# Will this change to a Trainium2 kernel pass its check?

The kernel runs 3 model parts in a row (bertl, mixerl, mpt1b) on the 8 cores of one Trainium2 chip. It is written with Tile and Bass and kept as a source tree under src/, which a build step joins into one file. The check builds it, runs it in the instruction-level simulator with the race detector on, and compares the outputs with a reference. The source before the change passes.

## The change

~~~diff
--- a/src/bertl/attention.py
+++ b/src/bertl/attention.py
@@ -12,14 +12,15 @@
     s.dve.wait(k.free[7])
 def idle(k, n, bank):
     a = k.a
-    rhs = a["ones"][:].unsqueeze(1).broadcast_to([128, 2, 128])
+    rhs = a["ones"][:].unsqueeze(1).broadcast_to([128, 4, 128])
     for _ in range(n):
-        k.nc.tensor.matmul(a.bank(bank)[:, :256].rearrange("p (a b) -> p a b", a=2), lhsT=a["ones"][:], rhs=rhs, start=True, stop=True)
+        k.nc.tensor.matmul(a.bank(bank).rearrange("p (a b) -> p a b", a=4), lhsT=a["ones"][:], rhs=rhs, start=True, stop=True)
 def project(k):
     flips = lambda tiles, dve: chain(*(inproj.flip_tile(k, j, dve) for j in tiles))
+    idle(k, 5, 6)
     for j in range(3):
         run(inproj.flip_tile(k, j))
-        idle(k, 3 if j < 2 else 0, 6)
+        idle(k, 2, 6)
     columns(k)
     for c0, t0, n in ((0, 0, 2), (320, 2, 3)):
         for w in ("wq", "wk"):
@@ -50,7 +51,7 @@
             run(own, 1 if i in (7, 12) else 0)
             if i == 9:
                 s.pe.wait(k.free[5])
-                idle(k, 6, 5)
+                idle(k, 3, 5)
         s.makes(s.dve.last(), a["mixA"])
         k.max_banks = (6, 7, 0, 1, 2, 3, 4, 5, 0, 1)
         run(scores.maxima(k, 1, 1, 4))
--- a/src/schedule.py
+++ b/src/schedule.py
@@ -61,10 +61,8 @@
         first = link.gather(a["allxA0"][:], a["x1TA"][:, 0], "R p k t -> S p R k t", hold=None)
         link.scatter(a["recvB"][:], a["mixB"][:], "R p S t -> S p R t")
         k.nc.scalar.preload_act_table_set("gelu_apprx_tanh_and_others")
-        consts.columns(k, "vecs1", "cols1", 6)
-        consts.selectors(k)
         residual.keep(k, "A")
-        warm(k, 20, 0)
+        warm(k, 12, 0)
         link.landed(first)
         link.gather(a["allxA1"][:], a["x1TA"][:, 1], "R p k t -> S p R k t", hold=True)
         for m in range(3):
@@ -82,6 +80,8 @@
             if j == 1:
                 outproj.flip_b(k)
                 link.gather(a["allxB"][:], a["x1TB"][:], "R p k t -> S p R k t")
+                consts.columns(k, "vecs1", "cols1", 6)
+                consts.selectors(k)
                 residual.keep(k, "B")
             down(k, "wd", f"hidA{j // 3}", j % 3, f"part{j}")
             send_part(k, link, f"rp{j}", f"part{j}")
~~~

## Review

The diff moves consts.columns for vecs1 and consts.selectors from before residual.keep A to the j == 1 branch of a later loop in src/schedule.py. Which calls lie around both positions, and which lie between them?

~~~text
$ cat -n src/schedule.py | sed -n '40,112p'
40	        first_link(k)
41	        second_link(k)
42	        third_link(k)
43	        fourth_link(k)
44	def up(k, w, x, hid, m, layer):
45	    k.stream.drip()
46	    cols, col = ("cols0", bertl.COL["b_up"]) if layer == "bertl" else ("cols1", mixerl.COL["b_c0up"])
47	    mlp.up(k, k.a[w], k.a[x], k.a[hid], m, k.a[cols], col)
48	def down(k, w, hid, j, part):
49	    k.stream.drip()
50	    mlp.down(k, k.a[w], k.a[hid], j, k.a[part])
51	def send_part(k, link, dst, src):
52	    link.scatter(k.a[dst][:], k.a[src][:], "R (S q) n -> S (R q) n", S=8)
53	def first_link(k):
54	    a = k.a
55	    with Link(k, "attention", 4, [a[n][:] for n in ("recvA", "recvB", "allxA0", "allxA1")]) as link:
56	        group_a(k)
57	        link.scatter(a["recvA"][:], a["mixA"][:], "R p S t -> S p R t")
58	        warm(k, 8, 3)
59	        outproj.project_a(k)
60	        group_b(k, lambda k: outproj.flip(k, "A"))
61	        first = link.gather(a["allxA0"][:], a["x1TA"][:, 0], "R p k t -> S p R k t", hold=None)
62	        link.scatter(a["recvB"][:], a["mixB"][:], "R p S t -> S p R t")
63	        k.nc.scalar.preload_act_table_set("gelu_apprx_tanh_and_others")
64	        consts.columns(k, "vecs1", "cols1", 6)
65	        consts.selectors(k)
66	        residual.keep(k, "A")
67	        warm(k, 20, 0)
68	        link.landed(first)
69	        link.gather(a["allxA1"][:], a["x1TA"][:, 1], "R p k t -> S p R k t", hold=True)
70	        for m in range(3):
71	            up(k, "wu", "allxA0", "hidA0", m, "bertl")
72	        outproj.project_b(k)
73	        up(k, "wu", "allxA0", "hidA0", 3, "bertl")
74	def second_link(k):
75	    a = k.a
76	    outs = [a[n][:] for n in ("allxB", *(f"rp{j}" for j in range(6)), "ht", "ot")]
77	    with Link(k, "tokens", 10, [*outs, k.every[0][0:768, :]]) as link:
78	        mpt1b_loads.up(k)
79	        for j in range(6):
80	            for m in range(2 * j, 2 * j + 2) if j < 2 else ():
81	                up(k, "wu", "allxA1", "hidA1", m, "bertl")
82	            if j == 1:
83	                outproj.flip_b(k)
84	                link.gather(a["allxB"][:], a["x1TB"][:], "R p k t -> S p R k t")
85	                residual.keep(k, "B")
86	            down(k, "wd", f"hidA{j // 3}", j % 3, f"part{j}")
87	            send_part(k, link, f"rp{j}", f"part{j}")
88	        up(k, "wu", "allxB", "hidB", 0, "bertl")
89	        for tiles in ([0, 1, 2, 3], [4], [5]):
90	            secondnorm.add_up(k, "A", tiles)
91	        secondnorm.second_norm(k, "A")
92	        tokennorm.norm(k)
93	        link.scatter(a["ht"][:], a["h"][:], "R (j q) (S c) -> S (R q) j c", S=8, q=16)
94	        for m in range(1, 4):
95	            up(k, "wu", "allxB", "hidB", m, "bertl")
96	        warm(k, 4, 0)
97	        for j in (6, 7):
98	            down(k, "wd", "hidB", j - 6, f"part{j}")
99	        warm(k, 7, 0)
100	        tokenmix.up(k)
101	        tokenmix.down(k)
102	        link.scatter(a["ot"][:], a["o2"][:], "R (S q) j c -> S (j q) (R c)", hold=True, S=8, q=16)
103	        for j in (8, 9):
104	            down(k, "wd", "hidB", j - 6, f"part{j}")
105	        warm(k, 10, 0)
106	        channelnorm.norm(k)
107	        rows_out(k, link, 0, 0, 6, a["y0A"][:])
108	def third_link(k):
109	    a = k.a
110	    outs = ("alln0", "alln1", *(f"mrp{j}" for j in range(6)), *(f"rp{j}" for j in range(6, 10)), "palln")
111	    with Link(k, "channels", 13, [a[n][:] for n in outs]) as link:
112	        channelnorm.flip(k)
~~~

Between the two positions stand residual.keep A, warm, link.landed, a gather, four up calls, outproj.project_b, and in second_link mpt1b_loads.up, four more up calls, a down call, a send_part, outproj.flip_b and the allxB gather; whether one reads cols1 is not shown. Following consts.columns and consts.selectors from the diff: which tiles, banks and engines do they use, and what do they wait on?

~~~text
$ cat -n src/common/consts.py | sed -n '1,60p'
1	from src.common.ctx import ALU, AX
2	from src.common.section import Section
3	def matrices(k):
4	    nc, a = k.nc, k.a
5	    with Section(k, "matrices") as s:
6	        z = s.pool.mark(nc.gpsimd.memset(a["ident"][:], 0.0))
7	        s.pool.wait(z)
8	        i = s.pool.mark(nc.gpsimd.affine_select(
9	            out=a["ident"][:], in_=a["ident"][:], compare_op=ALU.not_equal, fill=1.0, base=0, pattern=[[-1, 128]], channel_multiplier=1,
10	        ))
11	        s.pool.wait(i)
12	        s.ends(i, a["ident"])
13	        s.ends(s.pool.mark(nc.gpsimd.memset(a["bv"][:], 0.0)), a["bv"])
14	        s.ends(s.dve.mark(nc.vector.memset(a["ones"][:], 1.0)), a["ones"])
15	        s.ends(s.dve.mark(nc.vector.memset(a["v"][:], 1.0)), a["v"])
16	def other_heads(k):
17	    nc, a, m = k.nc, k.a, None
18	    with Section(k, "other_heads") as s:
19	        for name, rows, value in (("q0", slice(64, 128), 0.0), ("q1", slice(0, 64), 0.0), ("k0", slice(64, 128), 1.0), ("k1", slice(0, 64), 1.0), ("nm", slice(0, 128), 0.0)):
20	            s.pool.wait(m)
21	            m = s.pool.mark(nc.gpsimd.memset(a[name][rows], value))
22	            s.ends(m, a[name])
23	def selectors(k):
24	    nc, a = k.nc, k.a
25	    with Section(k, "selectors") as s:
26	        nc.vector.memset(a["selA"][:], 0.0)
27	        z = s.dve.mark(nc.vector.memset(a["selB"][:], 0.0))
28	        with nc.allow_low_precision("sums of one 1.0"):
29	            r = s.dve.mark(nc.vector.tensor_reduce(out=a["s16"][:], in_=a["ident"][:].rearrange("p (r q) -> p q r", q=16), axis=AX.X, op=ALU.add))
30	        s.dve.wait(r, z)
31	        for name, tiles in (("selA", 6), ("selB", 4)):
32	            for j in range(tiles):
33	                m = s.dve.mark(nc.vector.tensor_copy(out=a[name][:, j, 16 * j : 16 * j + 16], in_=a["s16"][:]))
34	        s.ends(m, *(a[n] for n in ("ident", "s16", "selA", "selB")))
35	def columns(k, vecs, cols, bank):
36	    nc, a = k.nc, k.a
37	    at = a[vecs].shape[0]
38	    with Section(k, "columns") as s:
39	        out = a.bank(bank)[:, :at]
40	        m = s.pe.mark(nc.tensor.matmul(out, lhsT=a[vecs][:], rhs=a["ident"][:at, :at], start=True, stop=True))
41	        s.dve.wait(m)
42	        m = s.dve.mark(nc.vector.tensor_copy(out=a[cols][:], in_=out))
43	        s.ends(m, a[vecs], a[cols], a["ident"], a.pairs[bank // 2])
~~~

src/common/consts.py shows columns writing bank 6 by a tensor matmul, copying to cols1 on the vector engine, reading vecs1 and ident, and ending pairs[3]; selectors writes selA, selB and s16 on the vector engine. From these names: where are these tiles placed, and which lines name them or cols1 again?

~~~text
$ grep -rnE '"?(selA|selB|s16|cols1|vecs1|vecs0)"|"ident"|"sel|pairs|"nm"|"v"\]|"x1TB"' src
src/mpt1b/norm.py:16:            bank = a.pairs[2][:, half, :256]
src/mpt1b/norm.py:19:                mm = nc.tensor.matmul(bank[:, n * 64 : (n + 1) * 64], lhsT=a["pn"][:64, f : f + 128], rhs=a["ident"][:64, :64], start=True, stop=True)
src/mpt1b/norm.py:27:            s.ends(e, a.pairs[2])
src/mpt1b/norm.py:28:        s.ends(full, a["pn"], a["ident"])
src/mpt1b/fold.py:8:    g0, g1 = (a["cols1"][:, COL["g_m"] + j : COL["g_m"] + j + 1] for j in (f, f + 8))
src/mpt1b/fold.py:13:        s.ends(m, w, tmp, a["cols1"])
src/mpt1b/finish.py:8:            odd = a["ident"][:64, 32 * g : 32 * g + 32].rearrange("p (x two) -> p x two", two=2)[:, :, 1]
src/mpt1b/finish.py:10:                c, bank = slice(512 * n, 512 * n + 512), a.pairs[2][:16, n, :]
src/mpt1b/finish.py:15:        s.ends(full, a["ident"], a["y1"])
src/mpt1b/finish.py:16:        s.ends(e, a["odd"], a.pairs[2])
src/mpt1b/finish.py:22:        full = s.pe.mark(nc.tensor.matmul(bank, lhsT=a["s16"][:], rhs=a[f"prp{i}"][:], start=True, stop=True))
src/mpt1b/finish.py:26:        s.ends(full, a["s16"], a[f"prp{i}"])
src/mpt1b/finish.py:27:        s.ends(e, a[f"y2_{i}"], a["odd"], a.pairs[2 + i % 4 // 2])
src/bertl/secondnorm.py:10:            bank = a.pairs[SUMS][:rows, n, :]
src/bertl/secondnorm.py:13:                mm = nc.tensor.matmul(bank, lhsT=a["sel" + g][:, j - tiles[0], :], rhs=rhs, start=j == tiles[0], stop=j == tiles[-1])
src/bertl/secondnorm.py:15:        s.ends(m, a.pairs[SUMS], a["sel" + g], *(a[f"rp{j}"] for j in js))
src/bertl/secondnorm.py:25:            m = s.dve.mark(nc.vector.tensor_tensor(out=x, in0=a.pairs[SUMS][:rows, n, :], in1=x, op=ALU.add))
src/bertl/secondnorm.py:27:        s.ends(m, a.pairs[SUMS])
src/bertl/inproj.py:14:            mm = nc.tensor.matmul(bank[:, n * 128 : (n + 1) * 128], lhsT=x[:, f::8], rhs=a["ident"][:], start=True, stop=True)
src/bertl/inproj.py:65:    dst = a["v"][:, 5 * b + t0 : 5 * b + t0 + n, :].rearrange("p t (x e) -> p t x e", x=4)[:, :, 0:4:3, :]
src/bertl/probs.py:15:        mm = nc.tensor.matmul(a.pairs[i][:, h, :w], lhsT=a[f"k{h}"][:, keys], rhs=a[f"q{h}"][:, cols], start=True, stop=True)
src/bertl/probs.py:17:    e = s.act.mark(nc.scalar.activation(out=a[f"p{slot}"][:, :, :w], in_=a.pairs[i][:, :, :w], func=ACT.Exp, scale=0.125))
src/bertl/probs.py:26:        lhsT = a["v"][:, 5 * b + r, 128 * h : 128 * h + 128]
src/bertl/plan.py:31:    "nm": (174080, (128, 10, 128), BF, 0, 1),
src/bertl/plan.py:41:    "x1TB": (202240, (128, 8, 64), BF, 2, 2),
src/bertl/outproj.py:12:        bank = a.pairs[pair][:rows, n, :]
src/bertl/outproj.py:26:        m = s.dve.mark(nc.vector.tensor_tensor(out=a[sn][:rows, c], in0=a.pairs[pair][:rows, n, :], in1=a["xb" + g][:, c], op=ALU.add))
src/bertl/outproj.py:43:        s.ends(m, a.pairs[pair], a["cols0"])
src/bertl/outproj.py:44:    s.ends(s.pe.last(), a["nrm" + g], a["ident"])
src/bertl/outproj.py:49:        s.ends(k.free[2], a["q0"], a["q1"], a.pairs[1])
src/bertl/outproj.py:50:        s.ends(s.pe.last(), a["nm"], a["ident"])
src/bertl/outproj.py:52:        s.ends(m, a["nrmA"], a.pairs[ROWS["A"][3]])
src/bertl/outproj.py:57:        s.ends(m, a["nrmB"], a.pairs[ROWS["B"][3]])
src/bertl/attention.py:9:    s.dve.wait(s.pe.mark(nc.tensor.matmul(out, lhsT=a["vecs0"][:], rhs=a["ident"][:22, :22], start=True, stop=True)))
src/bertl/attention.py:59:        names += ["xT0", "xT1", "ident", "ones", "wq", "wk", "wv", "vecs0", "cols0", "q0", "q1", "k0", "k1", "v", "bv", "nm", "part", "neg", "ls", "rec"]
src/bertl/attention.py:69:                s.ends(mark, a.pairs[bank // 2])
src/bertl/attention.py:76:        leave(k, ["ident", "q0", "q1", "k0", "k1", "v", "ls", "rec", *(f"p{i}" for i in range(4))])
src/bertl/scores.py:27:    neg, cols = a["neg"][:, tiles], a["nm"][:, tiles, :].rearrange("p t (h z) -> p t h z", h=2)
src/bertl/scores.py:38:        mm = nc.tensor.matmul(a.bank(i)[:, t * 128 : (t + 1) * 128], lhsT=a["nm"][:, 5 * b + i0 + t, :], rhs=a["ident"][:], start=True, stop=True)
src/bertl/loads.py:11:    for name in ("vecs0", "x0", "x1", "x2", "wq", "wk", "wv", *(f"x{j}" for j in range(3, 10))):
(88 lines in all)
~~~

The list showed secondnorm.py line 13 reading the selectors, fold.py line 8 reading cols1, and placements in src/bertl/plan.py, cut at 40 of 88 lines, so places of selA, selB, s16, cols1 and vecs1 are open. Which bytes and life spans does the plan give these tiles and the tiles near them?

~~~text
$ cat -n src/bertl/plan.py | sed -n '1,75p'
1	from src.common.ctx import BF, F32
2	PLAN = {
3	    "part": (4384, (128, 10, 2, 2), F32, 0, 1),
4	    "bv": (4544, (128, 128), BF, 0, 0),
5	    "neg": (4800, (128, 10, 2), F32, 0, 0),
6	    "wo": (34816, (128, 8, 1024), BF, 0, 2),
7	    "hidB": (38912, (128, 4, 4, 128), BF, 3, 3),
8	    "wu": (51200, (128, 8, 512), BF, 0, 3),
9	    "wd": (59392, (128, 4, 1024), BF, 0, 3),
10	    "recvA": (86016, (128, 8, 96), BF, 0, 1),
11	    "recvB": (87552, (128, 8, 64), BF, 0, 2),
12	    "y0B": (86016, (64, 1024), BF, 4, 5),
13	    "allxA0": (88576, (128, 8, 8, 48), BF, 0, 2),
14	    "allxA1": (94720, (128, 8, 8, 48), BF, 0, 2),
15	    "allxB": (100864, (128, 8, 8, 64), BF, 0, 3),
16	    "xT0": (129536, (128, 8, 640), BF, 0, 0),
17	    "xT1": (139776, (128, 8, 640), BF, 0, 0),
18	    "s": (133632, (128, 1024), F32, 1, 3),
19	    "t": (137728, (128, 1024), F32, 1, 3),
20	    "s2": (141824, (128, 1024), F32, 1, 4),
21	    "x1TA": (206336, (128, 2, 8, 48), BF, 1, 1),
22	    "t2": (145920, (128, 1024), F32, 2, 4),
23	    "wq": (150016, (128, 8, 128), BF, 0, 0),
24	    "wk": (152064, (128, 8, 128), BF, 0, 0),
25	    "wv": (154112, (128, 8, 128), BF, 0, 0),
26	    "q0": (156160, (128, 1280), BF, 0, 1),
27	    "q1": (158720, (128, 1280), BF, 0, 1),
28	    "k0": (161280, (128, 1280), BF, 0, 1),
29	    "k1": (163840, (128, 1280), BF, 0, 1),
30	    "v": (168960, (128, 10, 256), BF, 0, 1),
31	    "nm": (174080, (128, 10, 128), BF, 0, 1),
32	    "mixA": (176640, (128, 8, 96), BF, 0, 1),
33	    "mixB": (178176, (128, 8, 64), BF, 0, 1),
34	    "xbA": (183808, (96, 1024), F32, 0, 1),
35	    "xbB": (187904, (64, 1024), F32, 0, 2),
36	    "xoA": (202240, (96, 1024), BF, 0, 1),
37	    "xoB": (204288, (64, 1024), BF, 0, 1),
38	    "nrmB": (192000, (64, 1024), BF, 1, 2),
39	    "nrmA": (196096, (96, 1024), BF, 1, 1),
40	    "r_bab": (198144, (96, 1024), F32, 0, 2),
41	    "x1TB": (202240, (128, 8, 64), BF, 2, 2),
42	    "hidA0": (203264, (128, 4, 3, 128), BF, 2, 2),
43	    "hidA1": (206336, (128, 4, 3, 128), BF, 2, 2),
44	    "y0A": (209408, (96, 1024), BF, 2, 4),
45	}
46	for _i, _n in enumerate(("bo", "ga", "ba", "gm", "bm", "bd")):
47	    PLAN["r_" + _n] = (67584 + 2048 * _i, (96, 1024), BF, 0, 4 if _n in ("gm", "bm") else 2)
48	for _i in range(4):
49	    PLAN[f"p{_i}"] = (109056 + 2048 * _i, (128, 2, 512), BF, 1, 1)
50	PLAN["ls"] = (117248, (128, 512), F32, 1, 1)
51	PLAN["rec"] = (119296, (128, 512), F32, 1, 1)
52	for _j in range(10):
53	    PLAN[f"x{_j}"] = (109056 + 2048 * _j, (128, 1024), BF, 0, 0)
54	for _j in range(6):
55	    PLAN[f"part{_j}"] = (109056 + 2048 * _j, (128, 1024), BF, 2, 3)
56	    PLAN[f"rp{_j}"] = (121344 + 2048 * _j, (128, 1024), BF, 1, 3)
57	for _j in range(4):
58	    PLAN[f"part{6 + _j}"] = (43008 + 2048 * _j, (128, 1024), BF, 3, 4)
59	    PLAN[f"rp{6 + _j}"] = (100864 + 2048 * _j, (128, 1024), BF, 4, 4)
~~~

The diff also changes idle, its calls in project and its call on bank 5 at i == 9, with a larger bank write of 512 columns and five matmuls on bank 6 before the first flip. Following idle from the diff: what guards its writes to banks 5 and 6 in attention.py?

~~~text
$ cat -n src/bertl/attention.py | sed -n '1,80p'
1	from itertools import chain
2	from src.bertl import inproj, probs, residual, scores
3	from src.common.order import run, weave
4	from src.common.section import Section
5	FLIP_AT = 3
6	def columns(k):
7	    nc, a, s = k.nc, k.a, k.s
8	    out = a.bank(7)[:, :22]
9	    s.dve.wait(s.pe.mark(nc.tensor.matmul(out, lhsT=a["vecs0"][:], rhs=a["ident"][:22, :22], start=True, stop=True)))
10	    k.free[7] = s.dve.mark(nc.vector.tensor_copy(out=a["cols0"][:], in_=out))
11	    s.act.wait(k.free[7])
12	    s.dve.wait(k.free[7])
13	def idle(k, n, bank):
14	    a = k.a
15	    rhs = a["ones"][:].unsqueeze(1).broadcast_to([128, 2, 128])
16	    for _ in range(n):
17	        k.nc.tensor.matmul(a.bank(bank)[:, :256].rearrange("p (a b) -> p a b", a=2), lhsT=a["ones"][:], rhs=rhs, start=True, stop=True)
18	def project(k):
19	    flips = lambda tiles, dve: chain(*(inproj.flip_tile(k, j, dve) for j in tiles))
20	    for j in range(3):
21	        run(inproj.flip_tile(k, j))
22	        idle(k, 3 if j < 2 else 0, 6)
23	    columns(k)
24	    for c0, t0, n in ((0, 0, 2), (320, 2, 3)):
25	        for w in ("wq", "wk"):
26	            run(inproj.project(k, w, 0, c0, 320, dve=True))
27	        if c0 == 0:
28	            run(inproj.values(k, 0, t0, n))
29	            run(flips((3, 4), True))
30	    other = scores.both(k, 0, ((0, 4), (4, 1)))
31	    weave(chain(inproj.values(k, 0, t0, n), flips((5, 6, 7, 8, 9), False)), other)
32	    weave(chain(inproj.project(k, "wk", 1, 0, 320), inproj.project(k, "wq", 1, 0, 128)), other)
33	    run(other)
34	    run(inproj.project(k, "wk", 1, 320, 320, dve=True))
35	    while k.rows_due:
36	        scores.rows(k)
37	    k.max_banks = (6, 7, 2, 3)
38	    other = scores.both(k, 1, ((0, 1),))
39	    weave(inproj.values(k, 1, 0, 4), other)
40	    run(other)
41	    run(inproj.values(k, 1, 4, 1))
42	    scores.rows(k)
43	def group_a(k):
44	    a = k.a
45	    with Section(k, "attention") as s:
46	        project(k)
47	        late = inproj.project(k, "wq", 1, 128, 512, dve=True, bank=6, stops=(1, 3, 4, 5, 6))
48	        steps, own = probs.pipeline(k, (0, 1, 2), late), residual.own(k)
49	        for i in steps:
50	            run(own, 1 if i in (7, 12) else 0)
51	            if i == 9:
52	                s.pe.wait(k.free[5])
53	                idle(k, 6, 5)
54	        s.makes(s.dve.last(), a["mixA"])
55	        k.max_banks = (6, 7, 0, 1, 2, 3, 4, 5, 0, 1)
56	        run(scores.maxima(k, 1, 1, 4))
57	        run(own)
58	        names = [f"x{j}" for j in range(10)] + [f"p{i}" for i in range(4)]
59	        names += ["xT0", "xT1", "ident", "ones", "wq", "wk", "wv", "vecs0", "cols0", "q0", "q1", "k0", "k1", "v", "bv", "nm", "part", "neg", "ls", "rec"]
60	        leave(k, names)
61	def leave(k, names):
62	    a, s = k.a, k.s
63	    for line in (s.pe, s.act, s.dve):
64	        if line.last():
65	            s.ends(line.last(), *(a[n] for n in names))
66	    for bank in range(8):
67	        for mark in k.free[bank] if isinstance(k.free[bank], list) else [k.free[bank]]:
68	            if mark:
69	                s.ends(mark, a.pairs[bank // 2])
70	def group_b(k, flip):
71	    with Section(k, "group_b") as s:
72	        for i in probs.pipeline(k, (3,)):
73	            if i == FLIP_AT:
74	                flip(k)
75	        s.makes(s.dve.last(), k.a["mixB"])
76	        leave(k, ["ident", "q0", "q1", "k0", "k1", "v", "ls", "rec", *(f"p{i}" for i in range(4))])
~~~

plan.py shows no selA, selB, s16, cols1 or vecs1, so their places stay open; attention.py line 22 shows idle writing bank 6 and lines 52-53 bank 5 after a wait on k.free[5]. The hazards are ones or bank 6 before any wait, bank 5 columns 256-511, the bytes and readers of the selectors and cols1, and pairs[3]. From flip_tile and inproj.project in attention.py: which banks and waits do they use?

~~~text
$ cat -n src/bertl/inproj.py | sed -n '1,76p'
1	from src.bertl.config import COL
2	from src.common.ctx import ACT, ALU
3	def flip_tile(k, j, dve=True):
4	    nc, a, s = k.nc, k.a, k.s
5	    x, out = a[f"x{j}"], a[f"xT{j // 5}"]
6	    c = slice(j % 5 * 128, (j % 5 + 1) * 128)
7	    k.xt_ready[j] = []
8	    for half in range(2):
9	        i = 2 * (j % 2) + half
10	        bank = a.bank(i)
11	        s.pe.wait(k.free[i])
12	        for n in range(4):
13	            f = 4 * half + n
14	            mm = nc.tensor.matmul(bank[:, n * 128 : (n + 1) * 128], lhsT=x[:, f::8], rhs=a["ident"][:], start=True, stop=True)
15	        full = s.pe.mark(mm)
16	        src, dst = bank.rearrange("p (n t) -> p n t", n=4), out[:, 4 * half : 4 * half + 4, c]
17	        if half and dve:
18	            s.dve.wait(full)
19	            k.free[i] = s.dve.mark(nc.vector.tensor_copy(out=dst, in_=src))
20	        else:
21	            s.act.wait(full)
22	            k.free[i] = s.act.mark(nc.scalar.copy(out=dst, in_=src))
23	        k.xt_ready[j].append(k.free[i])
24	        yield
25	def turn(k):
26	    k.turns += 1
27	    return 4 + k.turns % 2
28	def project(k, w, b, c0, n, dve=False, bank=None, stops=(2, 5)):
29	    nc, a, s = k.nc, k.a, k.s
30	    cols, i = slice(b * 640 + c0, b * 640 + c0 + n), turn(k) if bank is None else bank
31	    bank = a.bank(i)[:, :n]
32	    s.pe.wait(k.free[i], *(k.xt_ready[5 * b + j] for j in range(c0 // 128, (c0 + n + 127) // 128)))
33	    for f in range(8):
34	        mm = nc.tensor.matmul(bank, lhsT=a[w][:, f, :], rhs=a[f"xT{b}"][:, f, c0 : c0 + n], start=f == 0, stop=f == 7)
35	        if f in stops:
36	            yield
37	    full, k.free[i] = s.pe.mark(mm), []
38	    for h in range(2):
39	        hp = slice(64 * h, 64 * h + 64)
40	        col = a["cols0"][hp, COL["b_" + w[1]] : COL["b_" + w[1]] + 1]
41	        line = s.dve if h and dve else s.act
42	        line.wait(full)
43	        if h and dve:
44	            inst = nc.vector.tensor_scalar(out=a[w[1] + "1"][hp, cols], in0=bank[hp], scalar1=col, scalar2=None, op0=ALU.add)
45	        else:
46	            inst = nc.scalar.activation(out=a[f"{w[1]}{h}"][hp, cols], in_=bank[hp], func=ACT.Identity, bias=col)
47	        k.free[i].append(line.mark(inst))
48	        k.qk_ready.setdefault((b, h), []).append(k.free[i][-1])
49	    yield
50	def values(k, b, t0, n):
51	    nc, a, s = k.nc, k.a, k.s
52	    i = turn(k)
53	    bank = a.bank(i)
54	    s.pe.wait(k.free[i], *(k.xt_ready[5 * b + j] for j in range(t0, t0 + n)))
55	    for t in range(n):
56	        for f in range(8):
57	            lhsT = a[f"xT{b}"][:, f, (t0 + t) * 128 : (t0 + t + 1) * 128]
58	            out = bank[:, t * 128 : (t + 1) * 128]
59	            nc.tensor.matmul(out, lhsT=lhsT, rhs=a["wv"][:, f, :], start=f == 0, stop=False)
60	        mm = nc.tensor.matmul(out, lhsT=a["ones"][:], rhs=a["bv"][:], start=False, stop=True)
61	        if t < n - 1:
62	            yield
63	    s.act.wait(s.pe.mark(mm))
64	    src = bank[:, : n * 128].rearrange("p (t h e) -> p t h e", t=n, h=2)
65	    dst = a["v"][:, 5 * b + t0 : 5 * b + t0 + n, :].rearrange("p t (x e) -> p t x e", x=4)[:, :, 0:4:3, :]
66	    k.free[i] = s.act.mark(nc.scalar.copy(out=dst, in_=src))
67	    k.v_ready[b] = k.free[i]
68	    yield
~~~

attention.py lines 48-53 place idle on bank 5 at step 9 of probs.pipeline, after a wait on k.free[5]; those lines did not show what bank 5 holds then. From probs.pipeline there: which banks does each step write and read, and when is k.free[5] set, so that columns 256 to 511 of bank 5 are known to be dead or live?

~~~text
$ cat -n src/bertl/probs.py | sed -n '1,75p'
1	from src.common.ctx import ACT, ALU
2	from src.common.order import run
3	LAG = 2
4	CHUNKS = ((0, 0, 3, "A", 0, 1, 4), (0, 3, 2, "A", 3, 1, 6), (1, 0, 1, "A", 5, 0, 4), (1, 1, 4, "B", 0, 0, 4))
5	def score(k, c, r):
6	    nc, a, s = k.nc, k.a, k.s
7	    b, t0, n = CHUNKS[c][:3]
8	    w = n * 128
9	    cols = slice((5 * b + t0) * 128, (5 * b + t0 + n) * 128)
10	    keys = slice((5 * b + r) * 128, (5 * b + r + 1) * 128)
11	    i = k.pair_turn = (k.pair_turn + 1) % 2
12	    slot = k.p_turn = (k.p_turn + 1) % 4
13	    s.pe.wait(k.free[2 * i], k.free[2 * i + 1], *(k.row_ready[5 * b + t] for t in range(t0, t0 + n)))
14	    for h in range(2):
15	        mm = nc.tensor.matmul(a.pairs[i][:, h, :w], lhsT=a[f"k{h}"][:, keys], rhs=a[f"q{h}"][:, cols], start=True, stop=True)
16	    s.act.wait(s.pe.mark(mm), k.p_free[slot])
17	    e = s.act.mark(nc.scalar.activation(out=a[f"p{slot}"][:, :, :w], in_=a.pairs[i][:, :, :w], func=ACT.Exp, scale=0.125))
18	    k.free[2 * i] = k.free[2 * i + 1] = e
19	    return e, slot
20	def add(k, c, r, e, slot):
21	    nc, a, s = k.nc, k.a, k.s
22	    b, _, n, _, _, _, bank = CHUNKS[c]
23	    w = n * 128
24	    s.pe.wait(e, k.free[bank], k.free[bank + 1], k.v_ready[b])
25	    for h in range(2):
26	        lhsT = a["v"][:, 5 * b + r, 128 * h : 128 * h + 128]
27	        mm = nc.tensor.matmul(a.bank(bank + h)[:, :w], lhsT=lhsT, rhs=a[f"p{slot}"][:, h, :w], start=r == 0, stop=r == 4)
28	    k.p_free[slot] = k.summed = s.pe.mark(mm)
29	def divide(k, c):
30	    nc, a, s = k.nc, k.a, k.s
31	    _, _, n, group, m0, _, bank = CHUNKS[c]
32	    w = n * 128
33	    b0, b1, ls, rec = a.bank(bank)[:, :w], a.bank(bank + 1)[:, :w], a["ls"][:, :w], a["rec"][:, :w]
34	    s.act.wait(k.summed, k.rec_free)
35	    nc.scalar.activation(out=ls[0:64], in_=b0[64:128], func=ACT.Ln)
36	    s.act.wait(s.act.mark(nc.scalar.activation(out=ls[64:128], in_=b1[0:64], func=ACT.Ln)))
37	    e = s.act.mark(nc.scalar.activation(out=rec, in_=ls, func=ACT.Exp, scale=-1.0))
38	    view = "p (j s q) -> p j s q"
39	    out = a["mix" + group][:].rearrange("p s (j q) -> p j s q", q=16)[:, m0 : m0 + n]
40	    s.dve.wait(e)
41	    for h, src in enumerate((b0, b1)):
42	        hp = slice(64 * h, 64 * h + 64)
43	        i0, i1 = (x[hp].rearrange(view, s=8, q=16) for x in (src, rec))
44	        k.free[bank + h] = k.rec_free = s.dve.mark(nc.vector.tensor_tensor(out=out[hp], in0=i0, in1=i1, op=ALU.mult))
45	def pipeline(k, chunks, other=iter(())):
46	    steps = [(c, r) for c in chunks for r in range(5)]
47	    made, due = [], {}
48	    for i in range(len(steps) + LAG):
49	        if i < len(steps):
50	            made.append(score(k, *steps[i]))
51	        run(other, 1)
52	        if i >= LAG:
53	            c, r = steps[i - LAG]
54	            add(k, c, r, *made[i - LAG])
55	            if r == 4:
56	                due[min(i + CHUNKS[c][5], len(steps) + LAG - 1)] = c
57	        if i in due:
58	            divide(k, due[i])
59	        yield i
~~~

plan.py did not show the places of the selectors or of cols1; attention.py line 45 and consts.py line 5 open a Section. From these: where does src/common define Section, ends, makes and pairs, and where are selA, selB, s16, cols1 and vecs1 placed?

~~~text
$ grep -rnE 'class |def (wait|ends|makes|mark|last|bank|__getitem__|__enter__|__exit__)|pairs|sel[AB]|s16|cols[01]|vecs[01]|PLAN' src/common
src/common/flip.py:4:    banks, full = [a.pairs[pair][:, half, : 4 * rows] for half in range(2)], []
src/common/warm.py:6:        out = a.pairs[pair][:, 0, :].rearrange("p (a b) -> p a b", a=4)
src/common/warm.py:9:        s.ends(s.pe.mark(mm), a["ones"], a.pairs[pair])
src/common/section.py:1:class Line:
src/common/section.py:4:    def mark(self, inst):
src/common/section.py:8:    def wait(self, *marks):
src/common/section.py:15:    def last(self):
src/common/section.py:17:class Sems:
src/common/section.py:25:class Section:
src/common/section.py:28:    def __enter__(self):
src/common/section.py:39:    def ends(self, mark, *tensors):
src/common/section.py:42:    def makes(self, mark, *tensors):
src/common/section.py:47:    def __exit__(self, *exc):
src/common/ctx.py:8:class Ctx:
src/common/arena.py:26:class Arena:
src/common/arena.py:30:        self.pairs = [nc.alloc_psum_tensor(f"pair{i}", [128, 2, 512], F32) for i in range(4)]
src/common/arena.py:31:    def __getitem__(self, name):
src/common/arena.py:36:    def bank(self, i):
src/common/arena.py:37:        return self.pairs[i // 2][:, i % 2, :]
src/common/stream.py:2:class Stream:
src/common/mlp.py:12:        bank = a.pairs[i][:, 0, :n]
src/common/mlp.py:21:        s.ends(e, a.pairs[i], hid, *([cols] if cols is not None else []))
src/common/mlp.py:28:            bank = a.pairs[i][:, n, :]
src/common/mlp.py:34:            s.ends(s.act.mark(nc.scalar.copy(out=out, in_=bank)), a.pairs[i], part)
src/common/consts.py:26:        nc.vector.memset(a["selA"][:], 0.0)
src/common/consts.py:27:        z = s.dve.mark(nc.vector.memset(a["selB"][:], 0.0))
src/common/consts.py:29:            r = s.dve.mark(nc.vector.tensor_reduce(out=a["s16"][:], in_=a["ident"][:].rearrange("p (r q) -> p q r", q=16), axis=AX.X, op=ALU.add))
src/common/consts.py:31:        for name, tiles in (("selA", 6), ("selB", 4)):
src/common/consts.py:33:                m = s.dve.mark(nc.vector.tensor_copy(out=a[name][:, j, 16 * j : 16 * j + 16], in_=a["s16"][:]))
src/common/consts.py:34:        s.ends(m, *(a[n] for n in ("ident", "s16", "selA", "selB")))
src/common/consts.py:43:        s.ends(m, a[vecs], a[cols], a["ident"], a.pairs[bank // 2])
src/common/plan.py:2:PLAN = {
src/common/plan.py:5:    "selA": (1024, (128, 6, 96), BF, 0, 5),
src/common/plan.py:6:    "selB": (2176, (128, 4, 64), BF, 0, 5),
src/common/plan.py:7:    "s16": (2688, (128, 16), BF, 0, 5),
src/common/plan.py:8:    "vecs0": (2816, (22, 128), BF, 0, 0),
src/common/plan.py:9:    "vecs1": (3072, (46, 128), BF, 0, 2),
src/common/plan.py:10:    "cols0": (3328, (128, 22), F32, 0, 3),
src/common/plan.py:11:    "cols1": (3424, (128, 46), F32, 0, 5),
src/common/plan.py:14:    PLAN[_n] = (512 + 32 * _i, (128, _w), I32, 0, 0)
(44 lines in all)
~~~

probs.py gives chunk 0 banks 4 and 5, divided at step 7; chunk 2 adds there from step 12. The common grep shows selA, selB, s16 and cols1 kept through stage 5, vecs1 through stage 2, and Section in src/common/section.py. From that hit: what do ends and makes list?

~~~text
$ cat -n src/common/section.py | sed -n '1,60p'
1	class Line:
2	    def __init__(self, section, eng, sem):
3	        self.section, self.eng, self.sem, self.n, self.seen = section, eng, sem, 0, {}
4	    def mark(self, inst):
5	        inst.then_inc(self.sem, 1)
6	        self.n += 1
7	        return self, self.n
8	    def wait(self, *marks):
9	        for m in marks:
10	            if isinstance(m, list):
11	                self.wait(*m)
12	            elif m is not None and m[0].section is self.section and self.seen.get(m[0], 0) < m[1]:
13	                self.eng.wait_ge(m[0].sem, m[1])
14	                self.seen[m[0]] = m[1]
15	    def last(self):
16	        return (self, self.n) if self.n else None
17	class Sems:
18	    def __init__(self, tc):
19	        names = ("pe", "act", "dve", "pool")
20	        self.sets = [{n: tc.alloc_semaphore(f"{n}_{i}") for n in names} for i in range(3)]
21	        self.turn = 0
22	    def take(self):
23	        self.turn += 1
24	        return self.sets[self.turn % len(self.sets)]
25	class Section:
26	    def __init__(self, k, name):
27	        self.k, self.name = k, name
28	    def __enter__(self):
29	        nc, sems = self.k.nc, self.k.sems.take()
30	        self.pe = Line(self, nc.tensor, sems["pe"])
31	        self.act = Line(self, nc.scalar, sems["act"])
32	        self.dve = Line(self, nc.vector, sems["dve"])
33	        self.pool = Line(self, nc.gpsimd, sems["pool"])
34	        self.done, self.sole, self.rest = {}, set(), []
35	        self.k.s = self
36	        self.guard = self.k.tc.tile_critical(name=self.name, done=self.done)
37	        self.guard.__enter__()
38	        return self
39	    def ends(self, mark, *tensors):
40	        if mark[0].section is self:
41	            self.rest.append((mark, tensors))
42	    def makes(self, mark, *tensors):
43	        self.sole.add((mark[0], mark[1]))
44	        self._list(mark, tensors)
45	    def _list(self, mark, tensors):
46	        self.done.setdefault((mark[0].sem, mark[1]), []).extend(t[:] for t in tensors)
47	    def __exit__(self, *exc):
48	        if exc[0] is None:
49	            for (line, n), tensors in self.rest:
50	                later = [i for i in range(n, line.n + 1) if (line, i) not in self.sole]
51	                if not later:
52	                    line.wait(line.last())
53	                    later = [line.mark(line.eng.nop())[1]]
54	                self._list((line, later[0]), tensors)
55	            for line in (self.pe, self.act, self.dve, self.pool):
56	                if line.n:
57	                    self.done.setdefault((line.sem, line.n), [])
58	        return self.guard.__exit__(*exc)
~~~

section.py shows done listing tensors per semaphore count and three semaphore sets taken in turn; what tile_critical does with done lies outside these lines. Still open from the diff: which lines over src name cols1, vecs1, the selectors or s16, and who calls fold?

~~~text
$ grep -rnE 'cols1|vecs1|sel[AB]|"sel"|"s16"|fold|stream\.|Stream\(|def drip|def keep|max_banks|consts\.' src
src/mpt1b/plan.py:5:    "fold0": (137728, (128, 512), F32, 4, 4),
src/mpt1b/plan.py:6:    "fold1": (139776, (128, 512), F32, 4, 4),
src/mpt1b/fold.py:4:def fold(k, i):
src/mpt1b/fold.py:7:    w, tmp = a[f"pwu{h}"], a[f"fold{i % 2}"]
src/mpt1b/fold.py:8:    g0, g1 = (a["cols1"][:, COL["g_m"] + j : COL["g_m"] + j + 1] for j in (f, f + 8))
src/mpt1b/fold.py:9:    with Section(k, f"fold{i}") as s:
src/mpt1b/fold.py:13:        s.ends(m, w, tmp, a["cols1"])
src/mpt1b/finish.py:22:        full = s.pe.mark(nc.tensor.matmul(bank, lhsT=a["s16"][:], rhs=a[f"prp{i}"][:], start=True, stop=True))
src/mpt1b/finish.py:26:        s.ends(full, a["s16"], a[f"prp{i}"])
src/mpt1b/loads.py:2:    k.stream.later(k.ins["mpt1b_w_up"], (k.a["pwu0"], 0), (k.a["pwu1"], 512))
src/mpt1b/loads.py:4:    k.stream.later(k.ins["mpt1b_w_down"], *((k.a[f"pwd{i}"], 512 * i) for i in range(4)))
src/bertl/secondnorm.py:13:                mm = nc.tensor.matmul(bank, lhsT=a["sel" + g][:, j - tiles[0], :], rhs=rhs, start=j == tiles[0], stop=j == tiles[-1])
src/bertl/secondnorm.py:15:        s.ends(m, a.pairs[SUMS], a["sel" + g], *(a[f"rp{j}"] for j in js))
src/bertl/attention.py:37:    k.max_banks = (6, 7, 2, 3)
src/bertl/attention.py:55:        k.max_banks = (6, 7, 0, 1, 2, 3, 4, 5, 0, 1)
src/bertl/scores.py:10:            c = k.max_banks[k.max_at % len(k.max_banks)]
src/bertl/loads.py:8:    k.stream.load(k.a[vecs], loads, queue)
src/bertl/loads.py:10:    a, ins, load = k.a, k.ins, k.stream.load
src/bertl/loads.py:22:    k.stream.load(k.a["bv"], [(k.a["bv"][0:1, :], k.ins["bertl_b_v"][:].unsqueeze(0))], k.nc.gpsimd)
src/bertl/loads.py:27:    stream.row(a["r_bo"], ins["bertl_b_o"])
src/bertl/loads.py:28:    stream.weight(a["wo"], ins["bertl_w_o"])
src/bertl/loads.py:30:        stream.row(a["r_" + n], ins["bertl_" + src])
src/bertl/loads.py:31:    stream.weight(a["wu"], ins["bertl_w_up"])
src/bertl/loads.py:32:    stream.weight(a["wd"], ins["bertl_w_down"])
src/bertl/loads.py:34:        stream.row(a["r_" + n], ins["bertl_" + src])
src/bertl/residual.py:11:def keep(k, g):
src/schedule.py:20:from src.mpt1b import fold, norm
src/schedule.py:26:    k.sems, k.stream = Sems(tc), stream.Stream(k)
src/schedule.py:32:        consts.matrices(k)
src/schedule.py:34:        consts.other_heads(k)
src/schedule.py:37:        bertl_loads.vectors(k, "vecs1", mixerl.VECS)
src/schedule.py:45:    k.stream.drip()
src/schedule.py:46:    cols, col = ("cols0", bertl.COL["b_up"]) if layer == "bertl" else ("cols1", mixerl.COL["b_c0up"])
src/schedule.py:49:    k.stream.drip()
src/schedule.py:64:        consts.columns(k, "vecs1", "cols1", 6)
src/schedule.py:65:        consts.selectors(k)
src/schedule.py:120:        folds, copies = iter(range(16)), iter(range(6))
src/schedule.py:121:        def unit(name, n_folds):
src/schedule.py:130:            for _ in range(n_folds):
src/schedule.py:131:                fold.fold(k, next(folds))
(68 lines in all)
~~~

The list, 40 of 68 lines, shows loads.py writing vecs1 through schedule.py line 37, and fold called from line 131, after the new position; drip's body was not shown, and 28 lines were cut. scores.py line 10 takes banks from k.max_banks. Following that line: which banks do maxima and rows use around the idle on banks 5 and 6, and behind which waits?

~~~text
$ cat -n src/bertl/scores.py | sed -n '1,60p'
1	from src.bertl.inproj import turn
2	from src.common.ctx import ALU, AX
3	def maxima(k, b, i0, n):
4	    nc, a, s = k.nc, k.a, k.s
5	    k.max_at = 0
6	    tiles = slice(5 * b + i0, 5 * b + i0 + n)
7	    keys = b * 640
8	    for i in range(n + 1):
9	        for h in range(2):
10	            c = k.max_banks[k.max_at % len(k.max_banks)]
11	            k.max_at += 1
12	            bank = a.bank(c)
13	            s.pe.wait(k.free[c], k.qk_ready[b, h])
14	            for t in range(n) if i == n else (i,):
15	                lhsT = a[f"q{h}"][:, (5 * b + i0 + t) * 128 : (5 * b + i0 + t + 1) * 128]
16	                kh = a[f"k{h}"]
17	                out, rhs = (bank, kh[:, keys : keys + 512]) if i < n else (bank[:, t * 128 : (t + 1) * 128], kh[:, keys + 512 : keys + 640])
18	                mm = nc.tensor.matmul(out, lhsT=lhsT, rhs=rhs, start=True, stop=True)
19	            s.dve.wait(s.pe.mark(mm))
20	            if i < n:
21	                out, src = a["part"][:, 5 * b + i0 + i, 1 - h, 0:1], bank
22	            else:
23	                out, src = a["part"][:, tiles, 1 - h, 1], bank[:, : n * 128].rearrange("p (t r) -> p t r", t=n)
24	            k.free[c] = last = s.dve.mark(nc.vector.tensor_reduce(out=out, in_=src, axis=AX.X, op=ALU.max))
25	            yield
26	    s.dve.wait(last)
27	    neg, cols = a["neg"][:, tiles], a["nm"][:, tiles, :].rearrange("p t (h z) -> p t h z", h=2)
28	    high, low = cols[:, :, :, 0], cols[:, :, :, 1]
29	    s.dve.wait(s.dve.mark(nc.vector.tensor_reduce(out=neg, in_=a["part"][:, tiles], axis=AX.X, op=ALU.max, negate=True)))
30	    s.dve.wait(s.dve.mark(nc.vector.tensor_copy(out=high, in_=neg)))
31	    k.rows_due.append((b, i0, n, s.dve.mark(nc.vector.tensor_tensor(out=low, in0=neg, in1=high, op=ALU.subtract))))
32	def rows(k, bank=None):
33	    nc, a, s = k.nc, k.a, k.s
34	    b, i0, n, neg = k.rows_due.pop(0)
35	    i = turn(k) if bank is None else bank
36	    s.pe.wait(k.free[i], neg)
37	    for t in range(n):
38	        mm = nc.tensor.matmul(a.bank(i)[:, t * 128 : (t + 1) * 128], lhsT=a["nm"][:, 5 * b + i0 + t, :], rhs=a["ident"][:], start=True, stop=True)
39	    s.act.wait(s.pe.mark(mm))
40	    cols = slice((5 * b + i0) * 128, (5 * b + i0 + n) * 128)
41	    nc.scalar.copy(out=a["q0"][64:66, cols], in_=a.bank(i)[64:66, : n * 128])
42	    k.free[i] = s.act.mark(nc.scalar.copy(out=a["q1"][0:2, cols], in_=a.bank(i)[0:2, : n * 128]))
43	    for t in range(5 * b + i0, 5 * b + i0 + n):
44	        k.row_ready[t] = k.free[i]
45	def both(k, b, parts):
46	    for i0, n in parts:
47	        yield from maxima(k, b, i0, n)
~~~

scores.py line 13 puts a wait on k.free[c] ahead of the maxima matmuls, and line 24 sets k.free[c] to the mark of the reduce that reads the bank; rows do likewise at lines 36 and 42. Still open from section.py line 36: when does tile_critical make an engine wait for earlier tiles such as ones?

~~~text
$ grep -rnE 'tile_critical|critical section|critical' docs
(library or docs, not printed)
~~~

The docs lines name an entry wait for a section's engines and a different rule with done=, whose details and the reuse of semaphore sets those lines did not show. Bank 5 and bank 6 are closed by probs.py and scores.py; ones at entry, the new section order and drip's body stay open, weighed as likely harmless. Does the changed kernel pass?

## Verdict

1. The change widens idle from 256 to 512 columns, puts five idle matmuls before the first flip and two after the third, halves the number of idle matmuls on bank 5, shortens warm, and moves columns and selectors behind the allxB gather.
2. The weightiest risk is bank 5 at step 9. Chunk 0 has its last add at step 6 and its divide at step 7 (probs.py 4, 52-58). Line 44 sets k.free[5] after the last read; attention.py 52 waits for it. Chunk 1 uses banks 6 and 7; late uses bank 6; chunk 2 first adds to bank 5 at step 12, with start=True. The upper 256 columns are dead too.
3. Bank 6: the first flips use banks 0-3 (inproj.py 9), columns bank 7. Later maxima matmuls on bank 6 stand behind idle on the tensor queue and use start=True (scores.py 13-18).
4. cols1 and the selectors: secondnorm.py 13 is reached from schedule.py 90, fold from 131, both after the new place. common/plan.py keeps vecs1 through stage 2, cols1 and the selectors through stage 5. The reader list was cut at 40 of 68 lines, so an unseen earlier reader remains open, but unlikely.
5. Still open: what orders the first idle behind the write of ones, which depends on tile_critical, and the changed turn of the three semaphore sets. The first likely holds, since section.py 36-54 hands the tiles and pairs named in ends and makes to tile_critical through done; the second likely holds too.

Forecast: passes.

## The check

~~~text
tile_stack_bertl_mixerl_mpt1b.py: 41 modules, 1367 lines
Relative error of output 0 in the simulator: 3.098e-03
Relative error of output 1 in the simulator: 4.709e-03
Relative error of output 2 in the simulator: 5.436e-03
1 passed
~~~

## What the pass rests on

The run passed, with relative errors of 3.098e-03, 4.709e-03 and 5.436e-03 for the three outputs. attention.py line 53 is the wait that separates the wider idle from the last reads of bank 5 by divide. If that wait alone is taken away, does the race detector report the idle matmul against a read in divide?

The wait on k.free[5] holds the idle matmuls of step 9 until the divide of chunk 0, issued in step 7, has read bank 5. Without it, the score of step 9 waits for the exponentials of step 7 through the pair's free marks, and add waits for those too; both stand ahead of divide on the scalar engine. Nothing read there then orders the tensor engine behind the Ln of probs.py line 36 or the multiply of line 44. The kernel should fail with a data race on bank 5.

~~~diff
--- a/src/bertl/attention.py
+++ b/src/bertl/attention.py
@@ -50,7 +50,6 @@
         for i in steps:
             run(own, 1 if i in (7, 12) else 0)
             if i == 9:
-                s.pe.wait(k.free[5])
                 idle(k, 3, 5)
         s.makes(s.dve.last(), a["mixA"])
         k.max_banks = (6, 7, 0, 1, 2, 3, 4, 5, 0, 1)
~~~

The build should succeed and the race detector should raise RaceCondition on pair2, with the idle matmul of attention.py writing bank 5 against a read by divide, at probs.py line 36 or line 44.

~~~text
tile_stack_bertl_mixerl_mpt1b.py: 41 modules, 1366 lines
E   concourse.bass_interp.WorkerRaceCondition: Worker process crashed during simulation: 1 (exit code 1), 2 (exit code 1), 3 (exit code 1), 4 (exit code 1), 5 (exit code 1), 6 (exit code 1), 7 (exit code 1), 8 (exit code 1)
E   Worker 1 raised bass_rust.PsumBankConflict: PSUM bank conflict (core 0): PE WRITE(pair2) and the earlier Activation READ(pair2) both use PSUM bank 5, partitions 0-31, and nothing orders them: the earlier instruction is Activation instruction #50 and engine PE is only synchronized with Activation instructions through #48. Two engines may not access one 2048-byte PSUM bank within the same 32-partition quadrant at the same time, reads included and whether or not their bytes overlap (here partitions 0-63 on Activation and 0-127 on PE): the bank is one single-ported RAM per partition and the hardware does not arbitrate. On trn2 the NEFF runs to completion and NRT reports TRAINIUM_NC_ERROR_TYPE_PSUM_COLLISION (NRT_EXEC_COMPLETED_WITH_ERR, code 1004), a colliding read can return corrupted data and a colliding Activation or DVE write is mostly dropped; measured for every pairing of a PE write, an Activation read or write and a DVE read or write in one block, clean across quadrants and across banks. Order the two with a semaphore wait, or put them on different banks. (neuron-cc's schedule
E   Prior Instruction I-928 : ACT Activation out=[dt.float32@timed_kernel/ls_924_set+32768:[[512, 64], [1, 384]]] in=[dt.float32@pair2_set+512:[[1024, 64], [1, 384]], 0, 1, 0] func=ActivationFunctionType.Ln  update:S[act_2]++1 layer=timed_kernel
E   Current Instruction I-951 :  PE Matmult out=[dt.float32@pair2_set+512:[[1024, 128], [1, 512]]] in=[dt.bfloat16@timed_kernel/ones_193_set:[[128, 128], [0, 4], [1, 128]], dt.bfloat16@timed_kernel/ones_193_set:[[128, 128], [1, 128]]] start_tensor_calc=True stop_tensor_calc=True tile_size=(128, 128) tile_position=(0, 0)  layer=timed_kernel
E   Prior READ AP: PhysicalAccessPattern(ap=[[1024, 64], [1, 384]], offset=512, dtype=dt.float32, dynamic_ap_info=None, memref='pair2', memsetref='pair2_set', shape_register=None, bass_ap=None)
E   Current WRITE AP: PhysicalAccessPattern(ap=[[1024, 128], [1, 512]], offset=512, dtype=dt.float32, dynamic_ap_info=None, memref='pair2', memsetref='pair2_set', shape_register=None, bass_ap=None)
E   Prior Instruction Traceback:
E     File "test_sim_stack_bertl_mixerl_mpt1b.py", line 1161, in test_tile_stack_bertl_mixerl_mpt1b
E       _rtest()
E     File "test_sim_stack_bertl_mixerl_mpt1b.py", line 867, in test_tile_stack_bertl_mixerl_mpt1b
E       _ret = tile_stack_bertl_mixerl_mpt1b_kernel(tc, ins, outs)
E     File "src/main.py:6, in tile_stack_bertl_mixerl_mpt1b_kernel
E       schedule__run(tc, ins, outs)
E     File "src/schedule.py:40, in schedule__run
E       schedule__first_link(k)
E     File "src/schedule.py:56, in schedule__first_link
E       bertl_attention__group_a(k)
E     File "src/bertl/attention.py:50, in bertl_attention__group_a
E       for i in steps:
E     File "src/bertl/probs.py:58, in bertl_probs__pipeline
E       bertl_probs__divide(k, due[i])
E     File "src/bertl/probs.py:36, in bertl_probs__divide
E       s.act.wait(s.act.mark(nc.scalar.activation(out=ls[64:128], in_=b1[0:64], func=common_ctx__ACT.Ln)))
E   Current Instruction Traceback:
E     File "test_sim_stack_bertl_mixerl_mpt1b.py", line 1161, in test_tile_stack_bertl_mixerl_mpt1b
E       _rtest()
E     File "test_sim_stack_bertl_mixerl_mpt1b.py", line 867, in test_tile_stack_bertl_mixerl_mpt1b
E       _ret = tile_stack_bertl_mixerl_mpt1b_kernel(tc, ins, outs)
E     File "src/main.py:6, in tile_stack_bertl_mixerl_mpt1b_kernel
E       schedule__run(tc, ins, outs)
E     File "src/schedule.py:40, in schedule__run
E       schedule__first_link(k)
E     File "src/schedule.py:56, in schedule__first_link
E       bertl_attention__group_a(k)
E     File "src/bertl/attention.py:53, in bertl_attention__group_a
E       bertl_attention__idle(k, 3, 5)
E     File "src/bertl/attention.py:17, in bertl_attention__idle
E       k.nc.tensor.matmul(a.bank(bank).rearrange("p (a b) -> p a b", a=4), lhsT=a["ones"][:], rhs=rhs, start=True, stop=True)
E   (The other workers' errors are in this exception's `raised`, and on stderr.)
1 failed
~~~

## Why

At step 9 of group_a in src/bertl/attention.py, the idle matmuls write bank 5, the second half of pair2. The wait on k.free[5] puts them behind the divide of chunk 0, whose multiply at src/bertl/probs.py line 44 sets that mark. The changed kernel passed with this wait. With the wait alone removed, the run failed with PsumBankConflict: the idle matmul's write met the Ln read of probs.py line 36, Activation instruction #50, while PE was synchronized with Activation only through #48. The runs do not isolate the width of idle, its matmuls on bank 6, the shorter warm or the moved columns and selectors calls.

In these runs, idle matmuls on bank 5 held behind the wait on divide's mark, and without that wait they failed against divide's read.

Read before the verdict: src/schedule.py:40-112, src/common/consts.py:1-60, src/bertl/plan.py:1-75, src/bertl/attention.py:1-80, src/bertl/inproj.py:1-76, src/bertl/probs.py:1-75, src/common/section.py:1-60, src/bertl/scores.py:1-60.
